# Will this change to a Trainium2 kernel pass its check?

The kernel runs 3 model parts in a row (fnetl, yuan, dsdec) on the 8 cores of one Trainium2 chip. It is written with Tile and Bass and kept as a source tree under src/, which a build step joins into one file. The check builds it, runs it in the instruction-level simulator with the race detector on, and compares the outputs with a reference. The source before the change passes.

## The change

~~~diff
--- a/src/dsdec/plan.py
+++ b/src/dsdec/plan.py
@@ -18,13 +18,13 @@
             b(f"rotT{i}", (ROT, S), BF16, turn, "attend"),
         ]
     return cache + [
-        b("wq", (P, 16, HEADS * 192), BF16, "att", "query"),
-        b("wkv", (P, 16, KV), BF16, "att", "query"),
-        b("uk", (P, CC, HEADS * P), BF16, "att", "mlp"),
+        b("wq", (P, 16, HEADS * 192), BF16, "mlp", "query"),
+        b("wkv", (P, 16, KV), BF16, "mlp", "query"),
+        b("uk", (P, CC, HEADS * P), BF16, "mlp", "mlp"),
         b("ukT", (P, HEADS, LAT), BF16, "mlp", "query"),
         b("uv", (P, CC, HEADS * P), BF16, "mlp", "mix"),
         b("turner", (P, P), BF16, "norm1", "query"),
-        b("wo", (P, HEADS, 2048), BF16, "mix", "mix"),
+        b("wo", (P, HEADS, 2048), BF16, "attend", "mix"),
         b("wgu", (P, 16, 2, 2 * HALF), BF16, "attend", "end"),
         b("wd0", (P, BLOCKS, 2048), BF16, "mix", "end"),
         b("wd1", (P, BLOCKS, 2048), BF16, "mix", "end"),
@@ -75,14 +75,14 @@
         return lambda t, ins: pieces(t[:], ins["dsdec_" + name][:, :, :].rearrange("(k p) h e -> p k (h e)", p=P))
     def whole(name):
         return lambda t, ins: pieces(t[:], tiles(ins["dsdec_" + name][:, :]))
-    load("uk", heads("w_uk"), "att")
-    load("wq", whole("w_q"), "att")
-    load("wkv", whole("w_kv"), "att")
+    load("uk", heads("w_uk"), "mlp")
+    load("wq", whole("w_q"), "mlp")
+    load("wkv", whole("w_kv"), "mlp")
     for b in range(SEQS):
         cache(b, "mlp")
     load("uv", heads("w_uv"), "mlp")
+    load("wo", whole("w_o"), "attend")
     load("wgu", lambda t, ins: gate_up_parts(t, ins["dsdec_w_gate"], ins["dsdec_w_up"]), "attend")
-    load("wo", whole("w_o"), "mix")
     for u in range(2):
         load(f"wd{u}", lambda t, ins, u=u: down_parts(t, ins["dsdec_w_down"], HALF, u), "mix")
     return out
--- a/src/schedule.py
+++ b/src/schedule.py
@@ -3,7 +3,7 @@
 from src.common import exchange, order, setup, vectors
 from src.common.kit import Kit
 from src.common.steps import STEP
-from src.common.types import ACT, BF16
+from src.common.types import ACT
 from src.dsdec import attend as dsdec_attend
 from src.dsdec import cache, finish, newtoken, query
 from src.dsdec import plan as dsdec_plan
@@ -82,20 +82,18 @@
     norm2.normed(k, "even")
     k.warm(2)
     bulk_o.attended(k, (4, 5, 6))
-    k.stream.gate(k.sb["y.x2T"][:1, 0, :16].bitcast(BF16))
-    k.stream.pump(STEP["att"])
     k.warm(2)
     thin_path.gate_up(k, (0, 1))
     k.stream.gate(k.sb["y.s"][64:65, :32])
     k.stream.pump(STEP["mlp"])
-    k.warm(1)
-    thin_path.down(k, (2, 3))
-    order.run(cache.turn_up_keys(k, (0, 1)))
     k.filler.add("norms", bulk_mlp.token_norms(k, (4, 5)))
     k.filler.add("gate_up", bulk_mlp.gate_up(k, FILL))
     k.filler.fill(6)
+    thin_path.down(k, (2, 3))
+    k.filler.fill(7)
     thin_path.finish(k, (0, 1))
-    k.filler.fill(6)
+    order.run(cache.turn_up_keys(k, (2, 3)))
+    k.filler.fill(7)
 def dsdec(k):
     query.run(k, (0, 1, 2, 3))
     for par in ("odd", "even"):
--- a/src/yuan/plan.py
+++ b/src/yuan/plan.py
@@ -32,7 +32,7 @@
         b("mixT", (P, HEADS, T), BF16, "att", "o"),
         b("wo", (P, HEADS, 2048), BF16, "qkv", "o"),
         b("wgu", (P, 2 * DK, 2, 2 * HALF), BF16, "qkv", "query"),
-        b("wd", (P, 2, BLOCKS, 2048), BF16, "qkv", "gate"),
+        b("wd", (P, 2, BLOCKS, 2048), BF16, "mlp", "gate"),
         b("small", (P, 2), F32, "mlp", "mlp"),
         b("part", (P, 512), BF16, "mlp", "query"),
         b("xg", (P, 2, 32), BF16, "mlp", "query"),
@@ -87,6 +87,6 @@
         gate_up = lambda t, ins, kts=kts: gate_up_parts(t[:, kts], ins["yuan_w_gate"], ins["yuan_w_up"], kts)
         load("wgu", gate_up, step)
     for u in range(2):
-        load("wd", lambda t, ins, u=u: down_parts(t[:, u], ins["yuan_w_down"], HALF, u), "qkv")
+        load("wd", lambda t, ins, u=u: down_parts(t[:, u], ins["yuan_w_down"], HALF, u), "mlp")
     return out
 
~~~

## Review

The change moves buffers and loads in src/dsdec/plan.py and src/yuan/plan.py and drops a gate in src/schedule.py. Which files make up src, so that the placement of buffers and the stream of loads can be found?

~~~text
$ wc -l src/*
    1 src/NAME
  206 src/build.py
   78 src/common/arena.py
   16 src/common/banks.py
   11 src/common/consts.py
   18 src/common/exchange.py
   20 src/common/kit.py
   27 src/common/norms.py
   26 src/common/order.py
   39 src/common/setup.py
    2 src/common/steps.py
   60 src/common/stream.py
   44 src/common/thin.py
   33 src/common/thin_mlp.py
   14 src/common/types.py
   82 src/common/vectors.py
   69 src/dsdec/attend.py
   39 src/dsdec/cache.py
   25 src/dsdec/config.py
   47 src/dsdec/finish.py
   28 src/dsdec/newtoken.py
   88 src/dsdec/plan.py
   30 src/dsdec/query.py
   19 src/fnetl/config.py
   46 src/fnetl/dft.py
   29 src/fnetl/handover.py
   45 src/fnetl/mlp.py
   44 src/fnetl/norm1.py
   31 src/fnetl/norm2.py
   64 src/fnetl/plan.py
    8 src/main.py
  127 src/schedule.py
   76 src/yuan/attend.py
   61 src/yuan/bulk_mlp.py
   31 src/yuan/bulk_o.py
   19 src/yuan/config.py
   91 src/yuan/plan.py
   35 src/yuan/prepare.py
   50 src/yuan/qkv.py
   17 src/yuan/thin_path.py
 1796 total
~~~

The listing showed 40 files, among them src/common/arena.py and src/common/stream.py. Which gates, pumps and filler stages follow the yuan attention in src/schedule.py, and what does dsdec run?

~~~text
$ cat -n src/schedule.py | sed -n '80,127p'
80	    order.run(bulk_o.project(k, FILL))
81	    norm2.added(k, "even", parts)
82	    norm2.normed(k, "even")
83	    k.warm(2)
84	    bulk_o.attended(k, (4, 5, 6))
85	    k.stream.gate(k.sb["y.x2T"][:1, 0, :16].bitcast(BF16))
86	    k.stream.pump(STEP["att"])
87	    k.warm(2)
88	    thin_path.gate_up(k, (0, 1))
89	    k.stream.gate(k.sb["y.s"][64:65, :32])
90	    k.stream.pump(STEP["mlp"])
91	    k.warm(1)
92	    thin_path.down(k, (2, 3))
93	    order.run(cache.turn_up_keys(k, (0, 1)))
94	    k.filler.add("norms", bulk_mlp.token_norms(k, (4, 5)))
95	    k.filler.add("gate_up", bulk_mlp.gate_up(k, FILL))
96	    k.filler.fill(6)
97	    thin_path.finish(k, (0, 1))
98	    k.filler.fill(6)
99	def dsdec(k):
100	    query.run(k, (0, 1, 2, 3))
101	    for par in ("odd", "even"):
102	        norm2.store(k, par)
103	    for b in range(3):
104	        order.run(cache.turn_cache(k, b, (0, 1, 2, 3)))
105	    norm2.output(k)
106	    k.filler.finish("gate_up")
107	    k.stream.pump(STEP["attend"])
108	    newtoken.run(k, 3)
109	    dsdec_attend.queries(k, 0)
110	    scored = dsdec_attend.scores(k, 1)
111	    k.filler.add("down", bulk_mlp.down(k, FILL))
112	    k.filler.fill(1.5)
113	    total = dsdec_attend.soften(k, *scored)
114	    dsdec_attend.flip(k, (0, 3))
115	    dsdec_attend.mix(k, total, 1)
116	    k.stream.pump(STEP["mix"])
117	    k.filler.fill(3.5)
118	    finish.mixed(k, (0, 2, 3))
119	    finish.project(k, 1)
120	    k.filler.fill(5)
121	    finish.attended(k, (0, 2))
122	    k.filler.finish("down")
123	    finish.gate_up(k, (0, 1))
124	    k.warm(1)
125	    finish.down(k, (2, 3))
126	    order.run(bulk_mlp.output(k, (4, 5, 6, 7)))
127	    finish.output(k, (0, 1))
~~~

The change moves birth steps of buffers in the plans. How does src/common/arena.py place buffers and which conflicts does it refuse?

~~~text
$ cat -n src/common/arena.py | sed -n '1,78p'
1	import math
2	import random
3	from dataclasses import dataclass
4	from concourse import mybir
5	SBUF_BYTES = 212_800
6	ALIGN = 64
7	@dataclass
8	class Buf:
9	    name: str
10	    shape: tuple
11	    dtype: object
12	    born: int
13	    dies: int
14	    landing: bool = False
15	    on: str = ""
16	    at: int = 0
17	    offset: int = -1
18	    @property
19	    def bytes(self):
20	        n = mybir.dt.size(self.dtype)
21	        for d in self.shape[1:]:
22	            n *= d
23	        return -(-n // ALIGN) * ALIGN
24	def fit(bufs):
25	    taken, top = [0] * (max(b.dies for b in bufs) + 1), 0
26	    for b in bufs:
27	        life, n = range(b.born, b.dies + 1), b.bytes // ALIGN
28	        busy = 0
29	        for step in life:
30	            busy |= taken[step]
31	        free, have = ~busy & (1 << 2 * SBUF_BYTES // ALIGN) - 1, 1
32	        while have < n:
33	            shift = min(have, n - have)
34	            free &= free >> shift
35	            have += shift
36	        at = (free & -free).bit_length() - 1
37	        b.offset = at * ALIGN
38	        for step in life:
39	            taken[step] |= (1 << n) - 1 << at
40	        top = max(top, b.offset + b.bytes)
41	    return top
42	def place(bufs):
43	    order = sorted((b for b in bufs if not b.on), key=lambda b: (-math.sqrt(b.bytes) * (b.dies - b.born + 2), b.name))
44	    best, dice = fit(order), random.Random(1)
45	    for _ in range(12_000):
46	        if best <= SBUF_BYTES:
47	            break
48	        high = [i for i, b in enumerate(order) if b.offset + b.bytes > SBUF_BYTES]
49	        at = dice.choice(high) if high and dice.random() < 0.7 else dice.randrange(len(order))
50	        to = dice.randrange(at + 1) if dice.random() < 0.8 else dice.randrange(len(order))
51	        changed = order[:]
52	        changed.insert(to, changed.pop(at))
53	        used = fit(changed)
54	        if used <= best:
55	            best, order = used, changed
56	        else:
57	            fit(order)
58	    assert best <= SBUF_BYTES, f"the buffers do not fit: {best} bytes at best"
59	    return {b.name: b for b in bufs}
60	class Arena:
61	    def __init__(self, pool, bufs):
62	        self.pool, self.plan, self.live = pool, place(bufs), {}
63	    def open(self, name):
64	        if name not in self.live:
65	            b = self.plan[name]
66	            self.live[name] = self.view(b) if b.on else self.pool.tile(list(b.shape), b.dtype, name=name, tag=name, offset=b.offset)
67	        return self.live[name]
68	    def view(self, b):
69	        base, n = self.open(b.on), 1
70	        for d in b.shape[1:]:
71	            n *= d
72	        flat = base[: b.shape[0], b.at : b.at + n]
73	        names = [f"d{i}" for i in range(1, len(b.shape))]
74	        sizes = dict(zip(names[1:], b.shape[2:]))
75	        return flat.rearrange(f"p ({' '.join(names)}) -> p {' '.join(names)}", **sizes)
76	    __getitem__ = open
77	    def landings(self):
78	        return [self.open(b.name)[:] for b in self.plan.values() if b.landing]
~~~

The change deletes one gate and one pump. What do gate and pump do in src/common/stream.py, and how are loads ordered behind them?

~~~text
$ cat -n src/common/stream.py | sed -n '1,60p'
1	from dataclasses import dataclass
2	RING = 24
3	WINDOW = 12
4	DMA = 16
5	PIECE = 704
6	PART = 96 * 1024
7	def cut(dst, src, axis, most):
8	    n = dst.shape[axis]
9	    cuts = -(-n // most)
10	    out = []
11	    for c in range(cuts):
12	        part = (slice(None),) * axis + (slice(c * n // cuts, (c + 1) * n // cuts),)
13	        out.append((dst[part], src[part]))
14	    return out
15	def pieces(dst, src):
16	    out = []
17	    for d, s in cut(dst, src, 2, PIECE):
18	        row = d.shape[2] * 2
19	        out += cut(d, s, 1, max(1, PART // (8 * row)))
20	    return out
21	def tiles(ap):
22	    return ap.rearrange("(k p) n -> p k n", p=128)
23	def down_parts(t, w, half, u):
24	    full = w[u * half : u * half + 256, :].rearrange("(b p) n -> p b n", p=128)
25	    rest = w[u * half + 256 : (u + 1) * half, :].unsqueeze(1)
26	    return pieces(t[:, :2, :], full) + pieces(t[: half - 256, 2:3, :], rest)
27	def gate_up_parts(t, gate, up, kts=slice(0, 16)):
28	    rows = slice(kts.start * 128, kts.stop * 128)
29	    both = [(t[:, : kts.stop - kts.start, i, :], tiles(w[rows, :])) for i, w in enumerate((gate, up))]
30	    return [part for dst, src in both for part in pieces(dst, src)]
31	@dataclass
32	class Load:
33	    buf: str
34	    parts: object
35	    step: int
36	class Stream:
37	    def __init__(self, kit, loads):
38	        self.kit, self.loads, self.turn = kit, list(loads), 0
39	        self.ring = [kit.tc.alloc_semaphore(f"stream{i}") for i in range(RING)]
40	    def gate(self, result):
41	        self.kit.nc.sync.dma_start(out=self.kit.sb["gate"][:, : result.shape[1]], in_=result)
42	    def pump(self, step, window=WINDOW):
43	        kit, parts = self.kit, []
44	        while self.loads and self.loads[0].step <= step:
45	            load = self.loads.pop(0)
46	            tile = kit.sb[load.buf]
47	            parts += [(tile, dst, src) for dst, src in load.parts(tile, kit.ins)]
48	        while parts:
49	            now, parts = parts[:RING], parts[RING:]
50	            self.section(now, window)
51	    def section(self, parts, window):
52	        sync, done, sems = self.kit.nc.sync, {}, []
53	        with self.kit.tc.tile_critical(name=f"stream_{self.turn}", done=done):
54	            for tile, dst, src in parts:
55	                sems.append(self.ring[self.turn % RING])
56	                self.turn += 1
57	                if len(sems) > window:
58	                    sync.wait_ge(sems[-1 - window], DMA)
59	                sync.dma_start(out=dst, in_=src).then_inc(sems[-1], DMA)
60	                done[(sems[-1], DMA)] = [tile]
~~~

The arena lets buffers share bytes when their born to dies ranges are disjoint, and a pump drops loads from the head of one list up to its step. What ranges do the yuan buffers carry?

~~~text
$ cat -n src/yuan/plan.py | sed -n '1,80p'
1	from src.common.arena import Buf
2	from src.common.steps import STEP
3	from src.common.stream import Load, down_parts, gate_up_parts, pieces, tiles
4	from src.common.types import BF16, CORES, F32, P
5	from src.yuan.config import BULK, DK, HALF, HEADS, SLOT, T, TILES
6	BLOCKS = 3
7	def bufs():
8	    def b(name, shape, dtype, born, dies, landing=False, on=""):
9	        return Buf("y." + name, shape, dtype, STEP[born], STEP[dies], landing, on)
10	    return [
11	        b("w3", (P, 3, DK, 256), BF16, "norm1", "qkv"),
12	        b("whigh", (P, 3, DK, 256), BF16, "norm1", "over"),
13	        b("tmp", (P, 2, 2, 3, 256), F32, "down", "over"),
14	        b("gain", (P, 2, DK), F32, "down", "over"),
15	        b("cs", (P, 3, 2, P), BF16, "norm1", "over"),
16	        b("csT", (P, 2, T), F32, "over", "qkv"),
17	        b("ga", (P, 2, DK), BF16, "norm1", "over"),
18	        b("swap", (P, P), BF16, "norm1", "qkv"),
19	        b("rope", (P, 3, T), F32, "qkv", "o"),
20	        b("plain", (P, 2, T), BF16, "qkv", "qkv"),
21	        b("turned", (P, 2, 2, T), F32, "qkv", "qkv"),
22	        b("in", (P, CORES, SLOT // 2), F32, "start", "qkv", True),
23	        b("vin", (P, DK, T), BF16, "qkv", "qkv"),
24	        b("qT", (P, HEADS, T), BF16, "qkv", "o"),
25	        b("kT", (P, HEADS, T), BF16, "qkv", "o"),
26	        b("v", (P, 3, HEADS * P), BF16, "qkv", "o"),
27	        b("mask", (P, P + 64), BF16, "norm1", "o"),
28	        b("p", (P, 2, T), F32, "att", "o"),
29	        b("pn", (P, 5, T), BF16, "att", "o"),
30	        b("pT", (P, 2, 4 * P), BF16, "att", "o"),
31	        b("stat", (P, 16), F32, "att", "o"),
32	        b("mixT", (P, HEADS, T), BF16, "att", "o"),
33	        b("wo", (P, HEADS, 2048), BF16, "qkv", "o"),
34	        b("wgu", (P, 2 * DK, 2, 2 * HALF), BF16, "qkv", "query"),
35	        b("wd", (P, 2, BLOCKS, 2048), BF16, "qkv", "gate"),
36	        b("small", (P, 2), F32, "mlp", "mlp"),
37	        b("part", (P, 512), BF16, "mlp", "query"),
38	        b("xg", (P, 2, 32), BF16, "mlp", "query"),
39	        b("sqt", (P, 2, 32), BF16, "mlp", "query"),
40	        b("row", (1, 32), F32, "mlp", "query"),
41	        b("s", (P, HALF), BF16, "mlp", "mlp"),
42	        b("hid", (P, HALF), BF16, "mlp", "mlp"),
43	        b("hidT", (P, BLOCKS, 64), BF16, "mlp", "mlp"),
44	        b("resT", (P, 2, CORES, 40), BF16, "start", "sum", True),
45	        b("partb", (P, 16, T), BF16, "o", "sum"),
46	        b("partd", (P, 2, CORES, BULK), BF16, "attend", "end"),
47	        b("recvb", (P, CORES, 2, T), BF16, "start", "sum", on="land.bulk1"),
48	        b("x2T", (P, 2, T), F32, "sum", "end"),
49	        b("x2g", (P, 2, T), BF16, "sum", "mlp"),
50	        b("sq", (P, 2, T), BF16, "sum", "sum"),
51	        b("ssrow", (1, T), F32, "sum", "mlp"),
52	        b("ss", (CORES, T), F32, "start", "query", True),
53	        b("xall", (P, CORES, 2, T), BF16, "start", "query", on="land.bulk0"),
54	        b("tok", (P, 4), F32, "mlp", "query"),
55	        b("diag", (P, 3, P), F32, "mlp", "query"),
56	        b("r2", (P, BULK), F32, "mlp", "query"),
57	        b("gs", (P, 2, 2, BULK), BF16, "mlp", "query"),
58	        b("hb", (P, 2 * BLOCKS, BULK), BF16, "mlp", "gate"),
59	        b("recvd", (P, 2, CORES, BULK), BF16, "start", "end", on="land.bulk1"),
60	        b("y1T", (P, 2, T), BF16, "mlp", "end"),
61	        b("rows", (P, 3, 256), BF16, "end", "end"),
62	        b("out", (P, 3, CORES, 256), BF16, "start", "end", on="land.bulk0"),
63	    ]
64	def loads():
65	    out = []
66	    def load(buf, parts, step="norm1"):
67	        out.append(Load("y." + buf, parts, STEP[step]))
68	    def qkv(half):
69	        rows = slice(half * DK * P, (half + 1) * DK * P)
70	        return lambda t, ins: [
71	            part for i, n in enumerate(("w_q", "w_k", "w_v")) for part in pieces(t[:, i], by_eight(ins["yuan_" + n][rows, :]))
72	        ]
73	    def by_eight(ap):
74	        return ap.rearrange("(p k) n -> p k n", k=DK)
75	    def gains(t, ins):
76	        return [(t[:], ins["yuan_g_a"][:].rearrange("(half p k) -> p half k", half=2, k=DK))]
77	    def rotary(t, ins):
78	        tables = [(i, ins["yuan_" + n]) for i, n in enumerate(("cos", "sin"))]
79	        full = [(t[:, :2, i, :64], table[: 2 * P, :].rearrange("(t p) f -> p t f", p=P)) for i, table in tables]
80	        return full + [(t[: T - 2 * P, 2, i, :64], table[2 * P :, :]) for i, table in tables]
~~~

A pump cuts its pieces into sections of at most 24, and a gate is a DMA on the sync queue. What ranges and steps do the dsdec buffers and loads carry before the change?

~~~text
$ cat -n src/dsdec/plan.py | sed -n '1,80p'
1	from src.common.arena import Buf
2	from src.common.steps import STEP
3	from src.common.stream import Load, down_parts, gate_up_parts, pieces, tiles
4	from src.common.types import BF16, CORES, F32, P
5	from src.dsdec.config import CC, HALF, HEADS, KV, LAT, PAD, ROT, ROW, S, SEQS, SI
6	BLOCKS = 3
7	ROWS = SEQS * PAD
8	def bufs():
9	    def b(name, shape, dtype, born, dies, landing=False, on=""):
10	        return Buf("d." + name, shape, dtype, STEP[born], STEP[dies], landing, on)
11	    late = ("mlp", "mlp"), ("mlp", "query"), ("mlp", "query")
12	    cache = []
13	    for i, (load, turn) in enumerate(late):
14	        cache += [
15	            b(f"lat{i}", (P, SI, LAT), BF16, load, "attend"),
16	            b(f"rot{i}", (P, SI, ROT), BF16, load, turn),
17	            b(f"latT{i}", (P, CC, S), BF16, turn, "attend"),
18	            b(f"rotT{i}", (ROT, S), BF16, turn, "attend"),
19	        ]
20	    return cache + [
21	        b("wq", (P, 16, HEADS * 192), BF16, "att", "query"),
22	        b("wkv", (P, 16, KV), BF16, "att", "query"),
23	        b("uk", (P, CC, HEADS * P), BF16, "att", "mlp"),
24	        b("ukT", (P, HEADS, LAT), BF16, "mlp", "query"),
25	        b("uv", (P, CC, HEADS * P), BF16, "mlp", "mix"),
26	        b("turner", (P, P), BF16, "norm1", "query"),
27	        b("wo", (P, HEADS, 2048), BF16, "mix", "mix"),
28	        b("wgu", (P, 16, 2, 2 * HALF), BF16, "attend", "end"),
29	        b("wd0", (P, BLOCKS, 2048), BF16, "mix", "end"),
30	        b("wd1", (P, BLOCKS, 2048), BF16, "mix", "end"),
31	        b("gc", (SEQS, LAT), BF16, "start", "attend"),
32	        b("cs", (SEQS, 2, 32), BF16, "start", "attend"),
33	        b("xg", (P, 2, 32), BF16, "gate", "end"),
34	        b("sqt", (P, 2, 32), BF16, "gate", "end"),
35	        b("row", (1, 32), F32, "gate", "end"),
36	        b("junk", (SEQS, LAT), BF16, "attend", "attend"),
37	        b("small", (P, 16), F32, "query", "end"),
38	        b("qn", (P, P), BF16, "query", "query"),
39	        b("kvn", (P, KV), BF16, "query", "query"),
40	        b("qT", (P, 96), BF16, "query", "query"),
41	        b("qsrc", (32, HEADS, ROW), BF16, "query", "attend"),
42	        b("qrow", (SEQS * 16, ROW), BF16, "start", "attend", True),
43	        b("kvrow", (SEQS, CORES, KV), BF16, "start", "attend", True),
44	        b("newrow", (SEQS, ROW), BF16, "attend", "attend"),
45	        b("kr", (SEQS, 2, 2, 32), F32, "attend", "attend"),
46	        b("newT", (P, CC + 1, 4), BF16, "attend", "attend"),
47	        b("qT5", (P, CC + 1, SEQS, PAD), BF16, "norm1", "attend"),
48	        b("own", (ROWS, SEQS), F32, "norm1", "attend"),
49	        b("p", (ROWS, S), BF16, "attend", "attend"),
50	        b("pT", (P, SI, ROWS), BF16, "attend", "attend"),
51	        b("pown", (ROWS, 4), BF16, "attend", "attend"),
52	        b("pnT", (SEQS, ROWS), BF16, "attend", "attend"),
53	        b("crow", (ROWS, LAT), BF16, "attend", "mix"),
54	        b("drow", (SEQS * 16, LAT), BF16, "start", "mix", True),
55	        b("cT", (P, CC, SEQS * 16), BF16, "mix", "mix"),
56	        b("mixT", (P, HEADS, 32), BF16, "norm1", "mix"),
57	        b("part", (P, 512), BF16, "mix", "end"),
58	        b("x2", (P, 2, 32), F32, "gate", "end"),
59	        b("s", (P, HALF), BF16, "last", "end"),
60	        b("hid", (P, HALF), BF16, "last", "end"),
61	        b("hidT", (P, BLOCKS, 64), BF16, "last", "end"),
62	        b("y", (P, 2, 32), BF16, "last", "end"),
63	        b("rows", (32, 256), BF16, "last", "end"),
64	        b("all", (24, CORES, 256), BF16, "start", "end", True),
65	    ]
66	def loads():
67	    out = []
68	    def load(buf, parts, step):
69	        out.append(Load("d." + buf, parts, STEP[step]))
70	    def cache(b, step):
71	        for name in ("lat", "rot"):
72	            past = f"dsdec_{name}_past"
73	            load(f"{name}{b}", lambda t, ins, past=past: pieces(t[:], tiles(ins[past][b])), step)
74	    def heads(name):
75	        return lambda t, ins: pieces(t[:], ins["dsdec_" + name][:, :, :].rearrange("(k p) h e -> p k (h e)", p=P))
76	    def whole(name):
77	        return lambda t, ins: pieces(t[:], tiles(ins["dsdec_" + name][:, :]))
78	    load("uk", heads("w_uk"), "att")
79	    load("wq", whole("w_q"), "att")
80	    load("wkv", whole("w_kv"), "att")
~~~

Steps are looked up by name in STEP. What is the order and number of each step, and where else is STEP used?

~~~text
$ grep -rnE 'STEP|split\(' src
src/schedule.py:5:from src.common.steps import STEP
src/schedule.py:24:        k.stream.pump(STEP["start"], window=99)
src/schedule.py:50:    k.stream.pump(STEP["norm1"])
src/schedule.py:71:    k.stream.pump(STEP["qkv"])
src/schedule.py:86:    k.stream.pump(STEP["att"])
src/schedule.py:90:    k.stream.pump(STEP["mlp"])
src/schedule.py:107:    k.stream.pump(STEP["attend"])
src/schedule.py:116:    k.stream.pump(STEP["mix"])
src/common/setup.py:3:from src.common.steps import STEP
src/common/setup.py:8:    end = STEP["end"]
src/common/setup.py:11:        Buf("select", (P, len(TILES), HALF), BF16, 0, STEP["o"]),
src/common/steps.py:1:ORDER = "start dft norm1 up down norm2 over qkv att o sum mlp query attend mix gate last end".split()
src/common/steps.py:2:STEP = {name: i for i, name in enumerate(ORDER)}
src/common/vectors.py:3:from src.common.steps import STEP
src/common/vectors.py:22:    end = STEP["end"]
src/common/vectors.py:24:        Buf("vrow", (P, 1024), BF16, 0, STEP["norm1"]),
src/common/vectors.py:25:        Buf("vsel", (P, 5, P), BF16, 0, STEP["norm1"]),
src/common/vectors.py:26:        Buf("vecs", (TOTAL, P), BF16, 0, STEP["norm1"]),
src/common/vectors.py:27:        Buf("vown", (2 * len(OWN), P), BF16, 0, STEP["norm1"]),
src/build.py:31:            out |= {(a.asname or a.name).split(".")[0] for a in n.names}
src/build.py:50:            ours = isinstance(n, ast.ImportFrom) and (n.level or (n.module or "").split(".")[0] == "src")
src/build.py:51:            ours = ours or isinstance(n, ast.Import) and any(a.name.split(".")[0] == "src" for a in n.names)
src/build.py:101:                    short = (a.asname or a.name).split(".")[0]
src/build.py:111:            line = self.text.split("\n")[n.lineno - 1].encode()
src/build.py:146:        lines = [x.encode() for x in self.text.rstrip("\n").split("\n")]
src/fnetl/plan.py:2:from src.common.steps import STEP
src/fnetl/plan.py:9:        return Buf("f." + name, shape, dtype, STEP[born], STEP[dies], on=on[0], at=on[1])
src/fnetl/plan.py:48:        out.append(Load("f." + buf, parts, STEP["start"]))
src/dsdec/plan.py:2:from src.common.steps import STEP
src/dsdec/plan.py:10:        return Buf("d." + name, shape, dtype, STEP[born], STEP[dies], landing, on)
src/dsdec/plan.py:69:        out.append(Load("d." + buf, parts, STEP[step]))
src/yuan/plan.py:2:from src.common.steps import STEP
src/yuan/plan.py:9:        return Buf("y." + name, shape, dtype, STEP[born], STEP[dies], landing, on)
src/yuan/plan.py:67:        out.append(Load("y." + buf, parts, STEP[step]))
~~~

The change moves cache.turn_up_keys from banks (0, 1) to (2, 3) and later in the order. What does it read, write and take in PSUM?

~~~text
$ cat -n src/dsdec/cache.py | sed -n '1,39p'
1	from src.common.types import ALU, AXIS_X, P
2	from src.dsdec.config import CC, FIRST, HEADS, LAT, PAD, ROT, SEQS, SI
3	def turn_cache(k, b, banks):
4	    nc, lat, rot = k.nc, k.sb[f"d.lat{b}"], k.sb[f"d.rot{b}"]
5	    for c in range(CC):
6	        ps = k.ps.flip(banks)
7	        for i in range(SI):
8	            nc.tensor.transpose(ps[:, i * P : (i + 1) * P], lat[:, i, c * P : (c + 1) * P], k.ident[:])
9	        k.evac(k.sb[f"d.latT{b}"][:, c, :], ps[:, :])
10	        yield 0.6
11	    ps = k.ps.flip(banks)
12	    for i in range(SI):
13	        nc.tensor.transpose(ps[:ROT, i * P : (i + 1) * P], rot[:, i, :], k.ident[:])
14	    k.evac(k.sb[f"d.rotT{b}"][:, :], ps[:ROT, :])
15	    yield 0.6
16	def turn_up_keys(k, banks):
17	    for h in range(HEADS):
18	        ps = k.ps.flip(banks, cols=LAT)
19	        for c in range(CC):
20	            k.nc.tensor.transpose(ps[:, c * P : (c + 1) * P], k.sb["d.uk"][:, c, h * P : (h + 1) * P], k.ident[:])
21	        k.evac(k.sb["d.ukT"][:, h, :], ps[:, :])
22	        yield 0.3
23	def rotation(k):
24	    nc, turner = k.nc, k.sb["d.turner"]
25	    cos, sin = k.cols["dsdec_cos"], k.cols["dsdec_sin"]
26	    nc.vector.tensor_scalar_mul(turner[:], k.ident[:], cos)
27	    new = turner[:].rearrange("p (h two f) -> p h two f", h=HEADS, two=2)
28	    one = k.ident[:].rearrange("p (h two f) -> p h two f", h=HEADS, two=2)
29	    for to in range(2):
30	        nc.vector.scalar_tensor_tensor(new[:, :, to, :], one[:, :, 1 - to, :], sin, new[:, :, to, :], op0=ALU.mult, op1=ALU.add)
31	def pads(k):
32	    nc = k.nc
33	    nc.gpsimd.memset(k.sb["d.qT5"][:], 0.0)
34	    nc.gpsimd.memset(k.sb["d.mixT"][:, :, :FIRST], 0.0)
35	    own = k.sb["d.own"]
36	    rows = SEQS * PAD
37	    nc.vector.tensor_reduce(
38	        out=own[:], in_=k.ident[:rows, :rows].rearrange("p (b h) -> p b h", h=PAD), axis=AXIS_X, op=ALU.add
39	    )
~~~

The thin path now runs around the filler. What do gate_up, down and finish in src/yuan/thin_path.py read and write?

~~~text
$ cat -n src/yuan/thin_path.py | sed -n '1,17p'
1	from src.common import thin, thin_mlp
2	from src.common.types import ALU
3	from src.yuan.config import BULK, EPS, HALF
4	def gate_up(k, banks):
5	    sb = k.sb
6	    rstd = thin.rstd(k, sb["y.ss"][:, BULK:], sb["y.small"], banks[1], EPS)
7	    shared = sb["y.xall"][:, :, :, BULK:]
8	    ps = thin_mlp.gate_up(k, shared, lambda kt: sb["y.wgu"][:, kt], HALF, banks[0])
9	    thin_mlp.hidden(k, ps, HALF, rstd, sb["y.s"], sb["y.hid"])
10	def down(k, banks):
11	    sb = k.sb
12	    thin_mlp.turn_hidden(k, sb["y.hid"], sb["y.hidT"], HALF, banks[0])
13	    thin.reduce(k, thin_mlp.down(k, sb["y.hidT"], lambda u: sb["y.wd"][:, u], HALF, banks[1]), sb["y.part"])
14	def finish(k, banks):
15	    y1 = k.sb["y.y1T"][:, :, BULK:]
16	    k.nc.vector.tensor_tensor(y1, thin.own_sum(k, banks[0]), k.sb["y.x2T"][:, :, BULK:], op=ALU.add)
17	    thin.share(k, y1, k.cols["dsdec_g_a own"], ("y.xg", "y.sqt", "y.row"), banks[1])
~~~

The bulk filler now starts ahead of the thin down product. What does src/yuan/bulk_mlp.py take in banks and buffers?

~~~text
$ cat -n src/yuan/bulk_mlp.py | sed -n '1,61p'
1	from src.common import norms
2	from src.common.thin_mlp import blocks
3	from src.common.types import ACT, ALU, CORES, P
4	from src.yuan.bulk_o import own_sum
5	from src.yuan.config import BULK, EPS, HALF, TILES
6	PARTS = [(u, b, at, n) for u in range(2) for b, (at, n) in enumerate(blocks(HALF))]
7	NORM_TILES = [(at, min(P, BULK - at)) for at in range(0, BULK, P)]
8	def token_norms(k, banks):
9	    nc, r2, ss, tok, diag = k.nc, k.sb["y.r2"], k.sb["y.ss"], k.sb["y.tok"], k.sb["y.diag"]
10	    ps = k.ps.take(banks[0], cols=8)
11	    for i, (at, n) in enumerate(NORM_TILES):
12	        nc.tensor.matmul(ps[:n, i : i + 1], ss[:, at : at + n], k.sb["mean_of"][:, :1], start=True, stop=True)
13	    for i, (at, n) in enumerate(NORM_TILES):
14	        norms.rsqrt(k, tok[:n, i : i + 1], ps[:n, i : i + 1], EPS)
15	        nc.vector.tensor_scalar_mul(diag[:n, i, :n], k.ident[:n, :n], tok[:n, i : i + 1])
16	    yield 0.2
17	    ps = k.ps.take(banks[1], cols=BULK)
18	    for i, (at, n) in enumerate(NORM_TILES):
19	        nc.tensor.matmul(ps[:, at : at + n], k.sb["ones"][:n, :], diag[:n, i, :n], start=True, stop=True)
20	    nc.vector.tensor_copy(r2[:], ps[:, :])
21	    yield 0.8
22	def gate_up(k, banks):
23	    nc, x, r2, gs, hb = (k.nc, *(k.sb["y." + s] for s in ("xall", "r2", "gs", "hb")))
24	    for i, (u, b, at, n) in enumerate(PARTS):
25	        w, both, col = k.sb["y.wgu"], [], u * HALF + at
26	        for which in range(2):
27	            ps = k.ps.next(banks, cols=BULK)
28	            for kt in range(16):
29	                nc.tensor.matmul(ps[:n, :], w[:, kt, which, col : col + n], x[:, kt // 2, kt % 2, :BULK], start=kt == 0, stop=kt == 15)
30	                if kt == 7:
31	                    yield 1.1
32	            scaled = gs[:n, i % 2, which, :]
33	            nc.vector.tensor_tensor(scaled, ps[:n, :], r2[:n, :], op=ALU.mult)
34	            both.append(scaled)
35	            yield 1.1
36	        nc.scalar.activation(both[0], both[0], ACT.Silu)
37	        nc.vector.tensor_tensor(hb[:n, i, :], both[0], both[1], op=ALU.mult)
38	def down(k, banks):
39	    nc, wd, hb, part = k.nc, k.sb["y.wd"], k.sb["y.hb"], k.sb["y.partd"]
40	    for m in range(2):
41	        for owner in range(CORES):
42	            ps, at = k.ps.next(banks, cols=BULK), (2 * owner + m) * P
43	            for i, (u, b, _, n) in enumerate(PARTS):
44	                nc.tensor.matmul(ps[:, :], wd[:n, u, b, at : at + P], hb[:n, i, :], start=i == 0, stop=i == len(PARTS) - 1)
45	            k.evac(part[:, m, owner, :], ps[:, :])
46	            yield 0.9
47	        k.ex.scatter(k.sb["y.recvd"][:, m], part[:, m], "R p S t -> S p R t")
48	def output(k, banks):
49	    nc, y1T, rows, out = k.nc, k.sb["y.y1T"], k.sb["y.rows"], k.sb["y.out"]
50	    flips = [k.ps.flip((bank,), cols=256) for bank in banks[1:]]
51	    for m in range(2):
52	        ps = own_sum(k, k.sb["y.recvd"][:, m], banks[0])
53	        nc.vector.tensor_tensor(y1T[:, m, :BULK], ps[:, :], k.sb["y.x2T"][:, m, :BULK], op=ALU.add)
54	        yield 1.0
55	        for ps, (at, n) in zip(flips, TILES):
56	            nc.tensor.transpose(ps[:n, m * P : (m + 1) * P], y1T[:, m, at : at + n], k.ident[:])
57	    for tile, (ps, (at, n)) in enumerate(zip(flips, TILES)):
58	        k.evac(rows[:n, tile, :], ps[:n, :])
59	        k.ex.gather(out[:n, tile], rows[:n, tile, :], "R q d -> S q R d")
60	        nc.sync.dma_start(out=k.outs[1][at : at + n, :].rearrange("q (r d) -> q r d", r=8), in_=out[:n, tile])
61	        yield 0.2
~~~

token_norms and bulk gate_up take banks 4 to 7, thin down takes 2 and 3, finish 0 and 1, and ssrow, s, hid and hidT die at mlp (step 11). Hazards to follow are H1 arena bytes under the moved loads, H2 PSUM banks 2 and 3, H3 queue order around sync, H4 late readers past mlp or query. The fillers and query.run follow each other at the step border. What does src/dsdec/query.py read, and on which banks?

~~~text
$ cat -n src/dsdec/query.py | sed -n '1,30p'
1	from src.common import thin
2	from src.common.types import P
3	from src.dsdec.config import EPS, FIRST, HEADS, KV, LAT, NOPE, ROT
4	def columns(k):
5	    wq, wkv = k.sb["d.wq"], k.sb["d.wkv"]
6	    def of(kt):
7	        head = wq[:, kt, :].rearrange("p (h n) -> p h n", h=HEADS)
8	        return head[:, 0, :NOPE], head[:, 1, :NOPE], head[:, :, NOPE:], wkv[:, kt, :]
9	    return of
10	def run(k, banks):
11	    nc, sb = k.nc, k.sb
12	    qT, qsrc = sb["d.qT"], sb["d.qsrc"]
13	    ps = k.ps.take(banks[0], cols=P)
14	    thin.project(k, ps, sb["land.rows"], columns(k))
15	    rstd = thin.rstd(k, sb["land.squares"][:], sb["d.small"], banks[1], EPS)
16	    heads, rest = slice(0, 96), slice(96, P)
17	    nc.vector.tensor_scalar_mul(sb["d.qn"][heads, :], ps[heads, :], rstd[heads])
18	    nc.scalar.mul(sb["d.kvn"][rest, :], ps[rest, :KV], rstd[rest])
19	    k.ex.scatter(sb["d.kvrow"][:], sb["d.kvn"][96 + FIRST :, :], "R (S b) n -> S b R n")
20	    flip = k.ps.flip(banks[3:], cols=96)
21	    nc.tensor.transpose(flip[:, :], sb["d.qn"][heads, :], k.ident[heads, heads])
22	    nc.vector.tensor_copy(qT[:], flip[:, :])
23	    for h in range(HEADS):
24	        ps = k.ps.take(banks[h], rows=32)
25	        nc.tensor.matmul(ps[:, :], qT[:, h * 32 : (h + 1) * 32], sb["d.ukT"][:, h, :], start=True, stop=True)
26	        k.evac(qsrc[:, h, :LAT], ps[:, :])
27	    ps = k.ps.take(banks[2], rows=32, cols=HEADS * ROT)
28	    nc.tensor.matmul(ps[:, :], qT[:, 64:96], sb["d.turner"][:], start=True, stop=True)
29	    nc.vector.tensor_copy(qsrc[:, :, LAT:], ps[:, :].rearrange("p (h r) -> p h r", h=HEADS))
30	    k.ex.scatter(sb["d.qrow"][:], qsrc[FIRST:, :, :], "R (S b) h n -> S (b R h) n")
~~~

When does src/yuan/bulk_o.py last use buffers that die at o or sum, relative to line 90?

~~~text
$ cat -n src/yuan/bulk_o.py | sed -n '1,31p'
1	from src.common.types import ACT, CORES, P
2	from src.yuan.config import HEADS, T
3	def project(k, banks):
4	    nc, mixT, wo, part = k.nc, k.sb["y.mixT"], k.sb["y.wo"], k.sb["y.partb"]
5	    for m in range(16):
6	        ps = k.ps.next(banks, cols=T)
7	        for h in range(HEADS):
8	            nc.tensor.matmul(ps[:, :], wo[:, h, m * P : (m + 1) * P], mixT[:, h, :], start=h == 0, stop=h == HEADS - 1)
9	        k.evac(part[:, m, :], ps[:, :])
10	        yield 0.35
11	    k.ex.scatter(k.sb["y.recvb"][:], part[:], "R p (S m) t -> S p R m t")
12	def own_sum(k, recv, bank, extra=None):
13	    ps = k.ps.take(bank, cols=recv.shape[-1])
14	    for r in range(CORES):
15	        k.nc.tensor.matmul(ps[:, :], k.ident[:], recv[:, r, :], start=r == 0, stop=extra is None and r == CORES - 1)
16	    if extra is not None:
17	        k.nc.tensor.matmul(ps[:, :], k.ident[:], extra, start=False, stop=True)
18	    return ps
19	def attended(k, banks):
20	    nc, x2T, x2g, sq = k.nc, k.sb["y.x2T"], k.sb["y.x2g"], k.sb["y.sq"]
21	    residual = k.sb["y.resT"][:].rearrange("p m r q -> p m (r q)")
22	    sums = k.ps.take(banks[2], cols=T, rows=1)
23	    for m in range(2):
24	        ps = own_sum(k, k.sb["y.recvb"][:, :, m], banks[m], residual[:, m, :])
25	        nc.vector.tensor_scalar_mul(x2g[:, m, :], ps[:, :], k.cols["yuan_g_m own"][:, m : m + 1])
26	        nc.scalar.activation(sq[:, m, :], ps[:, :], ACT.Square)
27	        nc.tensor.matmul(sums[:, :], k.sb["one_bf"][:], sq[:, m, :], start=m == 0, stop=m == 1)
28	        nc.vector.tensor_copy(x2T[:, m, :], ps[:, :])
29	    nc.scalar.copy(k.sb["y.ssrow"][:], sums[:, :])
30	    k.ex.gather(k.sb["y.xall"][:], x2g[:], "R p m t -> S p R m t")
31	    k.ex.gather(k.sb["y.ss"][:], k.sb["y.ssrow"][:], "R p t -> S (R p) t")
~~~

bulk_o.py reads mixT, wo, resT and sq ahead of line 85. Open: rot0 dies at mlp, yet turn_cache reads it at line 104. Does the changed kernel pass?

## Verdict

1. The change delays wq, wkv, uk and yuan wd to mlp, opens d.wo at attend, drops the gate and pump at lines 85-86, and puts filler work ahead of thin down.
2. Loads: pump pops the list head while its step is reached (stream.py 44-45). Yuan wd, then uk, wq and wkv, stay ahead of their readers after line 90. d.wo loads before finish.project.
3. Queue order: the gate on y.s follows its writer and needs no wd.
4. PSUM: a gate_up accumulation held over a yield lies in banks 4-7; thin down and turn_up_keys use 2 and 3, finish 0 and 1.
5. Arena: bulk_o.py uses the o and sum buffers before line 90. uk is read before query.
6. Heaviest risk, open: d.rot0 dies at mlp (plan.py 11, 16), yet turn_cache reads it at schedule.py 104, after query.run writes query-born qsrc, qn, kvn and qT. New placement could overlap them. Offsets were not printed; first fit likely puts rot0 in other space free at mlp. Whether all buffers fit is also unprinted, though likely.
7. Likely outcome: passes.

Forecast: passes.

## The check

~~~text
tile_stack_fnetl_yuan_dsdec.py: 38 modules, 1627 lines
Relative error of output 0 in the simulator: 2.918e-03
Relative error of output 1 in the simulator: 5.866e-03
Relative error of output 2 in the simulator: 6.558e-03
1 passed
~~~

## What the pass rests on

The changed kernel passed with errors of 2.918e-03, 5.866e-03 and 6.558e-03, which leaves the rot0 question unexplained. The wd range starts at mlp in src/yuan/plan.py, and its load step was moved to match. What does the check report if the load runs at line 71 while the range still starts at mlp?

The point to test is whether the load step of y.wd may lie before its born step. With born at mlp, the arena may give the bytes of y.wd to buffers living from qkv to sum. Loading at mlp puts the writes of y.wd behind their last uses. With the load back at qkv, y.wd should open first and is read by thin down and bulk down much later, so a buffer on its bytes must wait for uses that stand behind it in order. The kernel should fail at the build with a deadlock on tile slots.

~~~diff
--- a/src/yuan/plan.py
+++ b/src/yuan/plan.py
@@ -87,6 +87,6 @@
         gate_up = lambda t, ins, kts=kts: gate_up_parts(t[:, kts], ins["yuan_w_gate"], ins["yuan_w_up"], kts)
         load("wgu", gate_up, step)
     for u in range(2):
-        load("wd", lambda t, ins, u=u: down_parts(t[:, u], ins["yuan_w_down"], HALF, u), "mlp")
+        load("wd", lambda t, ins, u=u: down_parts(t[:, u], ins["yuan_w_down"], HALF, u), "qkv")
     return out
 
~~~

Tile's scheduler likely reports instructions or tile slots waiting, with a qkv to sum buffer waiting for the release of y.wd. The simulator likely never runs.

~~~text
tile_stack_fnetl_yuan_dsdec.py: 38 modules, 1627 lines
E   concourse.bass_interp.DeadlockException: Deadlock detected!
E   Tile y.wd_893 (needed by I-2444, InstRemoteWaitInc from src/common/stream.py:53) is waiting for a slot of tag 'y.wd' (without tag= or offset=, a tile's tag is its name) of pool 'arena' (bufs=1); live tiles on the bytes of that tag's free slots: f.affine2_413, y.resT_106.
E   If tiles on the same bytes must be live at the same time, give one of them other bytes, for example with offset= or a larger ring window.
Core 0 deadlocked waiting for tile slot y.wd_893 (space=SB, bytes=3145728, tag=Some("y.wd_arena_95")) in I-2444
(cores stuck: [0]; every core's waits and its program are in check.log)
1 failed
~~~

## Why

In src/yuan/plan.py the change moves the born step of y.wd and the step of its loads together from qkv to mlp. With only the loads put back to qkv, the build ended in a deadlock: y.wd waited for bytes on which f.affine2 and y.resT were live. The range of y.resT ends at sum, and bulk_o.attended reads it at schedule.py line 84, behind the qkv pump at line 71. The runs do not isolate d.wo, the dropped gate, the reordered fillers or the placement of d.rot0.

The try rightly expected a deadlock but took y.wd to open first; y.resT, a landing buffer born at start, was already live, and y.wd was the one waiting.

Loading y.wd at its born step held, at qkv before the change and at mlp after it, while loading at qkv with born at mlp failed.

Read before the verdict: src/schedule.py:80-127, src/common/arena.py:1-78, src/common/stream.py:1-60, src/yuan/plan.py:1-80, src/dsdec/plan.py:1-80, src/dsdec/cache.py:1-39, src/yuan/thin_path.py:1-17, src/yuan/bulk_mlp.py:1-61, src/dsdec/query.py:1-30, src/yuan/bulk_o.py:1-31.
